# Will this change to a Trainium2 kernel pass its check?

The kernel runs 3 model parts in a row (gptneo, difft, gpt2xl) on the 8 cores of one Trainium2 chip. It is written with Tile and Bass and kept as a source tree under src/, which a build step joins into one file. The check builds it, runs it in the instruction-level simulator with the race detector on, and compares the outputs with a reference. The source before the change passes.

## The change

~~~diff
--- a/src/common/arena.py
+++ b/src/common/arena.py
@@ -22,16 +22,18 @@
         bisect.insort(placed, (at, at + size, born, dies))
         out[name] = at
     return out, max((p[1] for p in placed), default=0)
-def pack(rows, limit=0, tries=80):
+def pack(rows, limit=0, tries=400):
     rng = random.Random(1)
-    weight = {n: (d - b + 1) * size for n, (size, b, d) in rows.items()}
-    best = None
-    for i in range(tries):
-        names = sorted(rows, key=lambda n: (-weight[n] * (rng.uniform(0.3, 1.0) if i else 1.0), n))
-        got = place(rows, names)
-        best = got if best is None or got[1] < best[1] else best
+    names = sorted(rows, key=lambda n: (-(rows[n][2] - rows[n][1] + 1) * rows[n][0], n))
+    best = place(rows, names)
+    for _ in range(tries):
         if best[1] <= limit:
             break
+        got = place(rows, names)
+        best = got if got[1] < best[1] else best
+        top = max(names, key=lambda n: got[0][n] + rows[n][0])
+        at = names.index(top)
+        names.insert(rng.randrange(at) if at else 0, names.pop(at))
     return best
 def spans(order):
     first, last = {"start": -1, "end": len(order)}, {"start": -1, "end": len(order)}
--- a/src/common/ctx.py
+++ b/src/common/ctx.py
@@ -1,4 +1,5 @@
 from src.common.world import ACT, ALU
+LAST = {}
 class Ctx:
     def __init__(self, tc, ins, outs, arena):
         self.tc, self.nc, self.ins, self.outs, self.arena = tc, tc.nc, ins, outs, arena
@@ -21,5 +22,5 @@
         return nc.vector.tensor_scalar(out=out, in0=in_, scalar1=scale, scalar2=bias, op0=ALU.mult, op1=ALU.add)
 def chain(nc, out, pairs, first=True, last=True):
     for i, (lhsT, rhs) in enumerate(pairs):
-        nc.tensor.matmul(out, lhsT=lhsT, rhs=rhs, start=first and i == 0, stop=last and i == len(pairs) - 1)
+        LAST["pe"] = nc.tensor.matmul(out, lhsT=lhsT, rhs=rhs, start=first and i == 0, stop=last and i == len(pairs) - 1)
 
--- a/src/common/partial.py
+++ b/src/common/partial.py
@@ -10,7 +10,7 @@
     return out
 def shaped(ps, act):
     return ps if act.ndim == 2 else ps.rearrange("p (r o) -> p r o", r=act.shape[1])
-def run(k, chunk, w, acts, tiles, name, pieces, on="aav"):
+def run(k, chunk, w, acts, tiles, name, pieces, on="a"):
     nc, a = k.nc, k.arena
     n = chunk.tokens
     per = tiles // pieces
--- a/src/common/rows.py
+++ b/src/common/rows.py
@@ -15,5 +15,6 @@
     width = rows.shape[1]
     whole = nc.dram_tensor(f"{chunk.name}_whole", [chunk.tokens, width], BF16)
     rows_to_root(k, whole[:, :], rows, stream, chunk.blocks)
+    yield
     nc.sync.dma_start(out=out[chunk.span, :], in_=whole[:, :])
 
--- a/src/common/stream.py
+++ b/src/common/stream.py
@@ -1,3 +1,5 @@
+from concourse import mybir
+from src.common.ctx import LAST
 RING = 16
 DESCRIPTOR = 1024
 class Weight:
@@ -12,28 +14,35 @@
 class Ring:
     def __init__(self, tc, name, count=RING):
         self.tc, self.sems, self.turn = tc, [tc.alloc_semaphore(f"{name}{i}") for i in range(count)], 0
-    def send(self, tiles, transfers):
+    def send(self, tiles, transfers, cap=DESCRIPTOR, after=None):
         sem = self.sems[self.turn % len(self.sems)]
         self.turn += 1
-        with self.tc.tile_critical(done={(sem, 16 * len(transfers)): tiles}):
+        with self.tc.tile_critical(done={(sem, 16 * len(transfers)): tiles}) as section:
             for engine, out, src in transfers:
-                engine.dma_start(out=out, in_=src, max_dma_last_dim=DESCRIPTOR).then_inc(sem, 16)
+                engine.dma_start(out=out, in_=src, max_dma_last_dim=cap).then_inc(sem, 16)
+        if after is not None:
+            wait = mybir.DependencyInfo(mybir.DependencyClass.Sync, mybir.DependencyReason.DATA)
+            self.tc.add_manual_dep(section, after.ins.name, wait, reason="a load that starts no earlier, to leave the DMA engines to the exchanges")
 class Stream:
     def __init__(self, k):
         self.k, self.lists, self.ring, self.weights = k, {}, Ring(k.tc, "load"), {}
-    def add(self, name, *sources):
-        self.lists[name] = sources
+    def add(self, name, *sources, turned=False, cap=DESCRIPTOR):
+        self.lists[name] = sources, turned, cap
     def issue(self, name):
         nc, a = self.k.nc, self.k.arena
         tiles, at, each = [], 0, None
+        sources, turned, cap = self.lists.pop(name)
         while f"{name}.{len(tiles)}" in a.table:
             piece = f"{name}.{len(tiles)}"
             tile, (p, kt, _) = a.new(piece), a.table[piece][0]
             each = each or kt
             transfers, col = [], 0
-            for src in self.lists[name]:
+            for src in sources:
                 cols = slice(col, col + src.shape[1])
                 col = cols.stop
+                if turned:
+                    transfers.append((nc.sync, tile[:, :, cols], src.rearrange("(p k) c -> p k c", p=p)[:, at : at + kt, :]))
+                    continue
                 full = min(kt, src.shape[0] // p - at)
                 step = full if src.shape[1] * 2 <= DESCRIPTOR else 1
                 for i in range(0, full, step or 1):
@@ -42,9 +51,8 @@
                 if full < kt:
                     rest = src.shape[0] - (at + full) * p
                     transfers.append((nc.sync, tile[:rest, full, cols], src[(at + full) * p :, :]))
-            self.ring.send([tile], transfers)
+            self.ring.send([tile], transfers, cap, LAST.get("pe"))
             tiles.append(tile)
             at += kt
         self.weights[name] = Weight(tiles, each)
-        del self.lists[name]
 
--- a/src/common/vectors.py
+++ b/src/common/vectors.py
@@ -1,23 +1,22 @@
 from src.common.world import BF16, F32
-ROWS = 3
+ROWS = 2
 TILES = {f"vec_rows{i}": ([128, 128], BF16, "start", "vec.turn") for i in range(ROWS)} | {f"vec_cols{i}": ([128, 128], F32, "start", "end") for i in range(ROWS)}
 class Vectors:
     def __init__(self, k):
         self.k, self.at = k, {}
-    def load(self, ring, tile, sources):
+    def load(self, tile, sources):
         k = self.k
-        rows, r, transfers = k.arena.new(f"vec_rows{tile}"), 0, []
+        rows, r, dma = k.arena.new(f"vec_rows{tile}"), 0, k.nc.gpsimd.dma_start
         k.nc.gpsimd.memset(rows[:], 0.0)
         for name, src in sources.items():
             full, rest = divmod(src.shape[0], 128)
             n = full + (rest > 0)
             self.at[name] = (tile, r, n)
-            transfers.append((k.nc.scalar, rows[r : r + full, :], src[: full * 128].rearrange("(k p) -> k p", p=128)))
+            dma(out=rows[r : r + full, :], in_=src[: full * 128].rearrange("(k p) -> k p", p=128))
             if rest:
-                transfers.append((k.nc.scalar, rows[r + full : r + n, :rest], src[full * 128 :].rearrange("(p k) -> k p", k=1)))
+                dma(out=rows[r + full : r + n, :rest], in_=src[full * 128 :].rearrange("(p k) -> k p", k=1))
             r += n
         assert r <= 128
-        ring.send([rows], transfers)
     def turn(self, tile):
         k = self.k
         ps = k.arena.bank("tp", [128, 128], BF16)
--- a/src/difft/finish.py
+++ b/src/difft/finish.py
@@ -5,10 +5,9 @@
     n = chunk.name
     y = a.new(f"{n}_y")
     yield from total.add_parts(k, f"{n}2", KT, PIECES[letter], a.get(f"{n}_x1"), y)
-    yield
     r = a.new(f"{n}_rows")
     yield from rows.to_rows(k, y[:], r[:], KT)
     if after:
         after(r)
-    rows.to_output(k, chunk, r[:], k.outs[1], n)
+    yield from rows.to_output(k, chunk, r[:], k.outs[1], n)
 
--- a/src/difft/plan.py
+++ b/src/difft/plan.py
@@ -16,7 +16,7 @@
     "d_cos": ([128, 4, 48], BF16, "d.const", every("qkv")),
     "d_sin": ([128, 4, 48], BF16, "d.const", every("qkv")),
     "d_h": ([128, KT, 128], BF16, "dA.qkv", every("qkv"), 2),
-    "d_rope": ([128, 2, 384], F32, "dA.qkv", every("qkv"), 2),
+    "d_rope": ([128, 2, 384], F32, "dA.qkv", every("qkv")),
     "d_qk": ([128, 2 * PAIR, DQ], BF16, "dA.qkv", every("qkv"), 2),
     "d_qT": ([DQ, PAIR, 512], BF16, "dA.qkv", every("attn")),
     "d_kT": ([DQ, PAIR, 512], BF16, "dA.qkv", every("attn")),
--- a/src/difft/proj.py
+++ b/src/difft/proj.py
@@ -7,7 +7,7 @@
     n = chunk.name
     mixT = a.get(f"{n}_mixT")
     acts = [mixT[:, c].rearrange("p r j t -> p (r j t)") for c in range(PAIR)]
-    yield from partial.run(k, chunk, k.w["d_wo"], acts, KT, f"{n}1", PIECES[letter])
+    yield from partial.run(k, chunk, k.w["d_wo"], acts, KT, f"{n}1", PIECES[letter], "av")
 def mid(k, letter, y):
     a, chunk = k.arena, CHUNKS[letter]
     n = chunk.name
--- a/src/gpt2xl/cache.py
+++ b/src/gpt2xl/cache.py
@@ -1,15 +1,18 @@
+from src.common.ctx import LAST
 from src.common.world import BF16
 from src.gpt2xl.config import DH, HEADS, PAIRS, SEQS
 from src.gpt2xl.plan import P
 HALF = SEQS // 2
-def load_keys(k, half):
+def load_keys(k, ring, half):
     src = k.ins[P + "k_past"][half * HALF : (half + 1) * HALF].rearrange("b h s e -> s (b h) e")
-    k.nc.sync.dma_start(out=k.arena.new("x_k")[:], in_=src)
-def load_values(k):
-    t = k.arena.new("x_v")
+    t = k.arena.new("x_k")
+    ring.send([t], [(k.nc.sync, t[:], src)], after=LAST.get("pe"))
+def load_values(k, ring):
+    t, transfers = k.arena.new("x_v"), []
     for b in range(0, SEQS, HALF):
         src = k.ins[P + "v_past"][b : b + HALF].rearrange("b h s e -> s (b h) e")
-        k.nc.sync.dma_start(out=t[:, b * HEADS : (b + HALF) * HEADS, :], in_=src)
+        transfers.append((k.nc.sync, t[:, b * HEADS : (b + HALF) * HEADS, :], src))
+    ring.send([t], transfers, after=LAST.get("pe"))
 def heads_of(j, b):
     at = b * HEADS + 2 * j
     return slice(at, at + (2 if j < PAIRS - 1 else 1))
@@ -17,7 +20,7 @@
     for j in range(PAIRS):
         for b in range(SEQS):
             yield j * SEQS + b, heads_of(j, b)
-def transpose_keys(k):
+def transpose_keys(k, ring):
     nc, a = k.nc, k.arena
     kT = a.new("x_kT")
     view = kT[:].rearrange("p (j b) s -> p j b s", b=SEQS)
@@ -33,6 +36,6 @@
                     nc.tensor.transpose(ps[:wide, j - j0, b, :], raw[:, heads, :].rearrange("s h e -> s (h e)"), a.get("ident")[:])
             k.evac(view[:wide, j0 : pairs.stop, half * HALF : (half + 1) * HALF, :], ps[:wide], on="a")
             if half == 0 and pairs.stop == PAIRS:
-                load_keys(k, 1)
+                load_keys(k, ring, 1)
             yield
 
--- a/src/gptneo/finish.py
+++ b/src/gptneo/finish.py
@@ -11,5 +11,5 @@
     yield
     r = a.new(f"{n}_rows")
     yield from rows.to_rows(k, y[:], r[:], KT)
-    rows.to_output(k, chunk, r[:], k.outs[0], n)
+    yield from rows.to_output(k, chunk, r[:], k.outs[0], n)
 
--- a/src/gptneo/norm.py
+++ b/src/gptneo/norm.py
@@ -2,29 +2,34 @@
 from src.common.rownorm import standardize
 from src.common.world import ALU, BF16, OWN
 from src.gptneo.config import CHUNKS, EPS, KT, WIDTH
-def load(k, ring, blocks=None):
-    for j in range(5) if blocks is None else blocks:
+def load(k, ring, blocks):
+    for j in blocks:
         t = k.arena.new(f"g_x{j}")
-        ring.send([t], [(k.nc.sync, t[:], k.ins["gptneo_x"][j * 128 : (j + 1) * 128, :])])
+        ring.send([t], [(k.nc.sync, t[:], k.ins["gptneo_x"][j * 128 : (j + 1) * 128, :])], cap=4096)
+def load_gains(k, ring):
+    t = k.arena.new("g_gb")
+    ring.send([t], [(k.nc.sync, t[:, i, :], k.ins[f"gptneo_{n}"][:].rearrange("(p k) -> p k", p=128)) for i, n in enumerate(("g_a", "b_a"))])
+    k.nc.scalar.copy(out=k.arena.new("g_gbf")[:], in_=t[:])
 def load_own(k):
     nc, x, t = k.nc, k.ins["gptneo_x"], k.arena.new("g_xown")
-    me = nc.sync.partition_id()
+    me = nc.gpsimd.partition_id()
     for j in range(5):
-        nc.sync.dma_start(out=t[j * OWN : (j + 1) * OWN, :], in_=x[bs.ds(me * OWN + j * 128, OWN), :])
+        nc.gpsimd.dma_start(out=t[j * OWN : (j + 1) * OWN, :], in_=x[bs.ds(me * OWN + j * 128, OWN), :])
+def standard(k, chunk):
+    for j in chunk.range:
+        xn = k.arena.new(f"g_xn{j}")
+        on = "a" if j == chunk.range[-1] else "v"
+        standardize(k, k.arena.get(f"g_x{j}")[:], xn[:], 128, WIDTH, EPS, on, xn[:])
+        yield
 def run(k, chunk):
     nc, a = k.nc, k.arena
-    g, b = k.vec["gptneo_g_a"], k.vec["gptneo_b_a"]
-    rows = []
-    for j in chunk.range:
-        xn = a.new(f"{chunk.name}_xn")
-        standardize(k, a.get(f"g_x{j}")[:], xn[:], 128, WIDTH, EPS, "av"[j != 1], xn[:])
-        rows.append(xn)
-    hT = a.get("g_hT")
+    gb, hT = a.get("g_gbf"), a.get("g_hT")
     for kt in range(KT):
         ps = a.bank(("tp", "at")[kt % 2], [128, chunk.tokens], BF16)
-        for i, xn in enumerate(rows):
-            nc.tensor.transpose(ps[:, i * 128 : (i + 1) * 128], xn[:, kt * 128 : (kt + 1) * 128], a.get("ident")[:])
-        k.evac(hT[:, kt, chunk.span], ps[:], scale=g[:, kt : kt + 1], bias=b[:, kt : kt + 1], on="av"[kt % 2])
+        for i, j in enumerate(chunk.range):
+            xn = a.get(f"g_xn{j}")[:].rearrange("t (p k) -> t k p", k=KT)
+            nc.tensor.transpose(ps[:, i * 128 : (i + 1) * 128], xn[:, kt, :], a.get("ident")[:])
+        k.evac(hT[:, kt, chunk.span], ps[:], scale=gb[:, 0, kt : kt + 1], bias=gb[:, 1, kt : kt + 1], on="av"[kt % 2])
         yield
 def residual(k):
     nc, a = k.nc, k.arena
--- a/src/gptneo/plan.py
+++ b/src/gptneo/plan.py
@@ -3,11 +3,13 @@
 from src.gptneo.config import CHUNKS, DH, HEADS, HIDDEN, KT, MT, PARTS, PIECES, WIDTH
 P = "gptneo_"
 SPEC = {P + n: cut(2, 1) for n in ("w_q", "w_k", "w_v", "w_up")} | {P + n: cut(2, 0) for n in ("w_o", "w_down")} | {P + "b_up": cut(1, 0)}
-VECTORS = ("g_a", "b_a", "b_o", "g_m", "b_m", "b_down", "b_up")
+VECTORS = ("b_o", "g_m", "b_m", "b_down", "b_up")
 COLS = HEADS * DH
 TILES = {
     "g_mean": ([128, 128], F32, "start", "gB.mid"),
-    "g_xown": ([80, WIDTH], BF16, "start", "g.own"),
+    "g_xown": ([80, WIDTH], BF16, "+g_xown", "g.own"),
+    "g_gb": ([128, 2, KT], BF16, "+g_gb", "+g_gb"),
+    "g_gbf": ([128, 2, KT], F32, "+g_gb", "gB.norm"),
     "g_hT": ([128, KT, 640], BF16, "gA.norm", "gB.qkv"),
     "g_qT": ([128, HEADS, 640], BF16, "gA.qkv", "gB.attn"),
     "g_kT": ([128, HEADS, 640], BF16, "gA.qkv", "gB.attn"),
@@ -22,11 +24,12 @@
 TILES |= st.rows("g_wup", [128, KT, HIDDEN], BF16, "gB.up", 4)
 TILES |= st.rows("g_wdown", [128, MT, WIDTH], BF16, ("gB.down", "gC.down"), 4)
 for j in range(5):
-    TILES[f"g_x{j}"] = ([128, WIDTH], BF16, "start", "gA.norm" if j < 2 else "gB.norm")
+    s = "AB"[j >= 2]
+    TILES[f"g_x{j}"] = ([128, WIDTH], BF16, "+g_x01" if j < 2 else "+g_x234", f"g{s}.stat")
+    TILES[f"g_xn{j}"] = ([128, WIDTH], BF16, f"g{s}.stat", f"g{s}.norm")
 for s, c in CHUNKS.items():
     n = c.name
     TILES |= {
-        f"{n}_xn": ([128, WIDTH], BF16, f"{n}.norm", f"{n}.norm", c.blocks),
         f"{n}_res": ([128, c.own, KT], F32, "g.own", "gA.fin" if s == "A" else ("gB.fin", "gC.fin")),
         f"{n}_mixT": ([128, HEADS, 8, c.blocks, 16], BF16, f"{n}.attn", f"{n}.wo"),
         f"{n}_x1": ([128, c.own, KT], F32, f"{n}.mid", f"{n}.mid"),
@@ -42,6 +45,8 @@
     }
     TILES |= partial.rows(f"{n}2", c, KT, PIECES, f"{n}.down", f"{n}.fin")
 def loads(stream, ins):
-    for n in ("w_q", "w_k", "w_v", "w_o", "w_up", "w_down"):
+    for n in ("w_q", "w_k", "w_v"):
+        stream.add("g_" + n.replace("_", ""), ins[P + n], turned=True, cap=4096)
+    for n in ("w_o", "w_up", "w_down"):
         stream.add("g_" + n.replace("_", ""), ins[P + n])
 
--- a/src/gptneo/proj.py
+++ b/src/gptneo/proj.py
@@ -7,7 +7,7 @@
     a, n = k.arena, chunk.name
     mixT = a.get(f"{n}_mixT")
     acts = [mixT[:, h].rearrange("p r j t -> p (r j t)") for h in range(HEADS)]
-    yield from partial.run(k, chunk, k.w["g_wo"], acts, KT, f"{n}1", PIECES)
+    yield from partial.run(k, chunk, k.w["g_wo"], acts, KT, f"{n}1", PIECES, "av")
 def mid(k, chunk):
     nc, a, n = k.nc, k.arena, chunk.name
     res, x1 = a.get(f"{n}_res"), a.new(f"{n}_x1")
--- a/src/order.py
+++ b/src/order.py
@@ -1,44 +1,48 @@
 TEXT = """
-+g_wq +g_wk +g_x +g_wv +g_xown
-gA.norm
-vec.turn
++g_x01 +g_gb +g_wq +g_wk +g_wv +g_x234 +g_xown
+gA.stat gA.norm
+gA.qkv*2 gA.attn*1 gB.stat*1 gA.qkv*1 gA.attn*1 gA.qkv*1 gB.stat*1 gA.qkv*2 gB.stat
 +g_wo +g_wup
-gA.qkv*2 gA.attn*1 gA.qkv*1 gA.attn*1 gA.qkv*3
-gA.attn*1 gB.norm*4 gA.attn*1 gB.norm*4 gA.attn*1 gB.norm*4 gA.attn gB.norm
-g.own d.const
+vec.turn gA.attn*2 gB.norm*5 gA.attn*1 gB.norm*5 gA.attn gB.norm
+g.own
 gA.wo
+gB.qkv*2 gB.attn*1 gB.qkv*1 gA.mid*2 gB.attn*1 gB.qkv*1 gA.mid gB.qkv
 +g_wdown
-gB.qkv*3 gA.mid*2 gB.qkv*1 gB.attn*1 gB.qkv*1 gA.mid gB.attn*1 gB.qkv*1 gB.attn*1 gB.qkv
-gB.attn*1 gA.up*2 gB.attn*1 gA.up*2 gB.attn*1 gA.up*2 gB.attn*1 gA.up*2 gB.attn
+gB.attn*2 gA.up*2 gB.attn*1 gA.up*2 gB.attn*1 gA.up*2 gB.attn*1 gA.up*2 gB.attn
+gB.wo d.const
+gA.up*4
 +d_wqkv +d_wo
-gB.wo
+gA.up*2 gB.mid*1 gA.up gB.mid*1 gA.down*1 gB.mid gA.down*4
 +x_k
-gA.up*6 gB.mid*1 gA.up gA.down*1 gB.mid*1 gA.down*1 gB.mid gA.down
-x.cache*3
-gB.up*4 gA.fin*2 gB.up*2 gA.fin*1 gB.up*2 x.cache*4 gB.up*4 dA.qkv*1 gB.up*2 dA.qkv gB.up
+gA.down
+gB.up*4 gA.fin*2 gB.up*2 gA.fin*1 gB.up*2 x.cache*2 gB.up*2 x.cache*2 gB.up*2 dA.qkv*1 gB.up*2 dA.qkv gB.up
 +d_wgu
-dA.attn*1 gB.down*1 gA.fin dA.attn*1 gB.down*2 dA.attn*1 gB.down*1 x.cache*2 dA.attn gB.down*1 dA.wo gB.down
-gC.down*2 dA.mid*1 gC.down*1 dA.mid gC.down
-+d_wdown +x_v
-gB.fin*2 x.cache gB.fin*1 dA.up*2 gC.fin*2 dA.up gC.fin*1 dA.down
-gB.fin
-+x_wqkv +x_wo
-dB.qkv*2 dA.fin*1 dB.attn*1 dB.qkv dA.fin dB.attn*1
-dC.qkv gC.fin dB.attn*1
-x.bias
+dA.attn*1 gB.down*1 gA.fin*1 dA.attn*1 gB.down*1 gA.fin*1 dA.attn*1 gB.down*1 x.cache*2 dA.attn gB.down*1 dA.wo gB.down
+gA.fin
++d_wdown
+gC.down*1 dA.mid*1 gC.down*1 dA.mid gC.down
+gB.fin*2 x.cache*2 gB.fin*1
+dA.up*2 gC.fin*2 dA.up gC.fin*1 dA.down
+x.cache gB.fin*1
+dB.qkv*2 dA.fin*1 dB.attn*1 dB.qkv dA.fin*1 dB.attn*1 dC.qkv*1 dA.fin*1 gB.fin*1 dB.attn*1 dC.qkv
++x_wqkv +x_wo x.bias
+gC.fin*1 dC.attn*1 dB.attn*1 gB.fin gC.fin*1 x.qkv*1 dC.attn*1 dB.attn dA.fin dC.attn*1
+dB.wo x.qkv dC.attn gC.fin
++x_v
+dC.wo
 +x_wup
-dC.attn*1 dB.attn*1 x.qkv*1 dC.attn*1 dB.attn x.qkv dC.attn*1
+x.attn*2 dB.mid*2 x.attn*2 dB.mid x.attn*1 dC.mid*1 x.attn*1
 +x_wdown
-dB.wo
-dC.attn
-dC.wo
-x.attn*5 dB.mid*2 x.attn*3 dB.mid x.attn dC.mid*1
-x.wo dC.mid
-dB.up*3 x.up*1 dB.up
-dB.down x.up
-dC.up*2 x.down dC.up
+dC.mid x.attn
+dB.up*2 x.wo dB.up
+dC.up
+dB.down
+dC.down
+x.up
 dB.fin*2
-dC.down
+x.down
+dB.fin*2
+dC.fin*3
 dB.fin
 x.fin
 dC.fin
--- a/src/schedule.py
+++ b/src/schedule.py
@@ -4,29 +4,25 @@
 from src.common.arena import Arena
 from src.common.ctx import Ctx
 from src.common.order import parse, play
-from src.common.stream import Ring, Stream
+from src.common.stream import Stream
 from src.common.vectors import Vectors
 from src.common.world import ENGINES
 from src.difft import enter as d_enter
 from src.difft import plan as d_plan
 from src.gpt2xl import enter as x_enter
 from src.gpt2xl import plan as x_plan
-from src.gptneo import norm as g_norm
 from src.gptneo import plan as g_plan
 BANKS = {"mm": (0, 3, 1), "at": (3, 3, 1), "tp": (6, 2, 1)}
-ORDERED = {ENGINES.PE}
+ORDERED = {ENGINES.PE, ENGINES.Activation, ENGINES.DVE, ENGINES.SP}
 def tables():
     return [consts.TILES, rownorm.TILES, colnorm.TILES, rsqrt.TILES, vectors.TILES, g_plan.TILES, d_plan.TILES, x_plan.TILES]
-def constants(k, ring):
+def constants(k):
     ins = k.ins
-    g_norm.load(k, ring, range(2))
     consts.build(k)
     k.vec = Vectors(k)
     named = lambda layer, names: {layer + n: ins[layer + n] for n in names}
-    k.vec.load(ring, 0, named(g_plan.P, g_plan.VECTORS[:2]))
-    k.vec.load(ring, 1, named(g_plan.P, g_plan.VECTORS[2:]) | named(d_plan.P, d_plan.VECTORS))
-    k.vec.load(ring, 2, named(x_plan.P, x_plan.VECTORS))
-    k.vec.turn(0)
+    k.vec.load(0, named(g_plan.P, g_plan.VECTORS) | named(d_plan.P, d_plan.VECTORS))
+    k.vec.load(1, named(x_plan.P, x_plan.VECTORS))
     consts.averager(k, "g_mean", 2048)
 def run(tc, ins, outs):
     places = parse(order.TEXT)
@@ -40,6 +36,6 @@
             loads(stream, ins)
         stack.enter_context(tc.manual_schedule(engines=ORDERED))
         with tc.nc.named_scope("start"):
-            constants(k, Ring(tc, "first", 10))
+            constants(k)
         play(k, places, stages.make(k, stream))
 
--- a/src/stages.py
+++ b/src/stages.py
@@ -31,6 +31,8 @@
     if what == "fin":
         return g_finish.run(k, letter, lambda: d_enter.Entry(k, letter, handed(k, letter)))
     chunk = G_CHUNKS[letter]
+    if what == "stat":
+        return g_norm.standard(k, chunk)
     if what == "norm":
         return g_norm.run(k, chunk)
     if what == "qkv":
@@ -59,11 +61,11 @@
         return d_mlp.down(k, letter)
     if what == "fin":
         return d_finish.run(k, letter, (lambda rows: x_enter.tokens(k, rows)) if letter == "A" else None)
-def gpt2xl(k, what):
+def gpt2xl(k, stream, what):
     if what == "bias":
         return once(lambda: (x_enter.constants(k), x_enter.biases(k)))
     if what == "cache":
-        return x_cache.transpose_keys(k)
+        return x_cache.transpose_keys(k, stream.ring)
     if what == "qkv":
         return x_enter.run(k)
     if what == "attn":
@@ -77,14 +79,18 @@
     if what == "fin":
         return x_mlp.finish(k)
 def load(k, stream, tile):
-    if tile == "g_x":
+    if tile == "g_x01":
+        return g_norm.load(k, stream.ring, range(2))
+    if tile == "g_x234":
         return g_norm.load(k, stream.ring, range(2, 5))
+    if tile == "g_gb":
+        return g_norm.load_gains(k, stream.ring)
     if tile == "g_xown":
         return g_norm.load_own(k)
     if tile == "x_k":
-        return x_cache.load_keys(k, 0)
+        return x_cache.load_keys(k, stream.ring, 0)
     if tile == "x_v":
-        return x_cache.load_values(k)
+        return x_cache.load_values(k, stream.ring)
     return stream.issue(tile)
 def make(k, stream):
     def stage(name):
@@ -92,11 +98,11 @@
             return once(lambda: load(k, stream, name[1:]))
         head, what = name.split(".")
         if head == "vec":
-            return once(lambda: (k.vec.turn(1), k.vec.turn(2)))
+            return once(lambda: (k.vec.turn(0), k.vec.turn(1)))
         if name == "d.const":
             return once(lambda: d_enter.constants(k))
         if head == "x":
-            return gpt2xl(k, what)
+            return gpt2xl(k, stream, what)
         letter = head[1:]
         return (gptneo if head[0] == "g" else difft)(k, letter, what)
     return stage
~~~

## Review

The diff turns rows.to_output into a generator with a yield before the final copy, puts ACT, DVE and SP in program order, and sends some more loads through one 16-semaphore ring. Who calls to_output, rows_to_root, tokens, Ring and tile_critical, and does each call still run the generator?

~~~text
$ grep -rnE 'to_output|rows_to_root|to_rows|x_enter\.|def tokens|def handed|Ring\(|tile_critical|add_manual_dep|alloc_semaphore|load_own|load_keys|\.load\(' src
src/stages.py:21:def handed(k, letter):
src/stages.py:61:        return d_finish.run(k, letter, (lambda rows: x_enter.tokens(k, rows)) if letter == "A" else None)
src/stages.py:64:        return once(lambda: (x_enter.constants(k), x_enter.biases(k)))
src/stages.py:68:        return x_enter.run(k)
src/stages.py:81:        return g_norm.load(k, stream.ring, range(2, 5))
src/stages.py:83:        return g_norm.load_own(k)
src/stages.py:85:        return x_cache.load_keys(k, 0)
src/gptneo/norm.py:9:def load_own(k):
src/gptneo/finish.py:13:    yield from rows.to_rows(k, y[:], r[:], KT)
src/gptneo/finish.py:14:    rows.to_output(k, chunk, r[:], k.outs[0], n)
src/schedule.py:22:    g_norm.load(k, ring, range(2))
src/schedule.py:26:    k.vec.load(ring, 0, named(g_plan.P, g_plan.VECTORS[:2]))
src/schedule.py:27:    k.vec.load(ring, 1, named(g_plan.P, g_plan.VECTORS[2:]) | named(d_plan.P, d_plan.VECTORS))
src/schedule.py:28:    k.vec.load(ring, 2, named(x_plan.P, x_plan.VECTORS))
src/schedule.py:43:            constants(k, Ring(tc, "first", 10))
src/common/world.py:17:    def tokens(self):
src/common/stream.py:14:        self.tc, self.sems, self.turn = tc, [tc.alloc_semaphore(f"{name}{i}") for i in range(count)], 0
src/common/stream.py:18:        with self.tc.tile_critical(done={(sem, 16 * len(transfers)): tiles}):
src/common/stream.py:23:        self.k, self.lists, self.ring, self.weights = k, {}, Ring(k.tc, "load"), {}
src/common/rows.py:1:from src.common.exchange import rows_to_root
src/common/rows.py:3:def to_rows(k, y, rows, tiles):
src/common/rows.py:13:def to_output(k, chunk, rows, out, stream):
src/common/rows.py:17:    rows_to_root(k, whole[:, :], rows, stream, chunk.blocks)
src/common/exchange.py:12:def rows_to_root(k, got, sent, stream, blocks):
src/difft/finish.py:10:    yield from rows.to_rows(k, y[:], r[:], KT)
src/difft/finish.py:13:    rows.to_output(k, chunk, r[:], k.outs[1], n)
src/gpt2xl/enter.py:20:def tokens(k, rows):
src/gpt2xl/cache.py:5:def load_keys(k, half):
src/gpt2xl/cache.py:36:                load_keys(k, 1)
~~~

The grep showed that both to_output callers are the two finish files, which the diff converts to yield from, and that stages.py line 61 passes x_enter.tokens as the dA.fin hook. New order runs dA.fin three times before x.qkv. What does tokens write and what does x.qkv read in enter.py?

~~~text
$ cat -n src/gpt2xl/enter.py | sed -n '1,70p'
1	from src.common.ctx import chain
2	from src.common.exchange import gather_tokens, scatter_sequences
3	from src.common.world import ALU, F32
4	from src.gpt2xl.config import COLS, KT, SCALE, TOKENS, WIDTH, rows_of
5	from src.gpt2xl.norm import norm
6	from src.gpt2xl.plan import P
7	def constants(k):
8	    nc, a = k.nc, k.arena
9	    half = a.new("x_half")
10	    nc.gpsimd.memset(half[:], 0.0)
11	    nc.gpsimd.memset(half[:64, 0:1], SCALE)
12	    nc.gpsimd.memset(half[64:, 1:2], SCALE)
13	def biases(k):
14	    nc, a, ins = k.nc, k.arena, k.ins
15	    t = a.new("x_bqkv")
16	    for i, n in enumerate(("b_q", "b_k", "b_v")):
17	        nc.gpsimd.dma_start(out=t[:, i * COLS : (i + 1) * COLS], in_=ins[P + n][:].partition_broadcast(TOKENS))
18	    for t, n in (("x_bo", "b_o"), ("x_bdown", "b_down")):
19	        nc.sync.dma_start(out=a.new(t)[:], in_=ins[P + n][:].partition_broadcast(TOKENS))
20	def tokens(k, rows):
21	    a = k.arena
22	    gather_tokens(k, a.new("x_in")[:, :1536], rows[1::2, :], "x")
23	def run(k):
24	    nc, a = k.nc, k.arena
25	    x, res = a.get("x_in"), a.new("x_res")
26	    nc.vector.tensor_copy(out=x[:, 1536:], in_=x[:, :64])
27	    nc.gpsimd.tensor_tensor(out=res[:], in0=x[:TOKENS], in1=a.get("x_bo")[:], op=ALU.add)
28	    h = norm(k, x[:TOKENS], P + "g_a", P + "b_a")
29	    yield
30	    w, out = k.w["x_wqkv"], a.new("x_qkv")
31	    for lo in range(0, 3 * COLS, 300):
32	        ps = a.bank("mm", [TOKENS, 300], F32)
33	        chain(nc, ps[:], [(h[: rows_of(kt), kt, :], w(kt)[: rows_of(kt), lo : lo + 300]) for kt in range(KT)])
34	        nc.vector.tensor_tensor(out=out[:, lo : lo + 300], in0=ps[:], in1=a.get("x_bqkv")[:, lo : lo + 300], op=ALU.add)
35	        yield
36	    mine = a.new("x_mine")
37	    nc.gpsimd.memset(mine[:, 3 * WIDTH :], 0.0)
38	    scatter_sequences(k, mine[:, : 3 * WIDTH], out[:], "x")
~~~

enter.py lines 20-26 showed that tokens, the dA.fin hook, makes x_in with a.new and gathers into it, and that x.qkv fetches x_in with a.get, reads it and overwrites columns from 1536. Hazards named so far: the hook late for x.qkv, a mistimed final copy after the new yield in to_output, and exchanges in a changed queue order. How do rows_to_root and gather_tokens of src/common/exchange.py wait and on which engine?

~~~text
$ cat -n src/common/exchange.py | sed -n '1,75p'
1	from src.common.world import GROUPS
2	def _send(k, got, sent, stream, **pattern):
3	    sync = got if got.ndim > 1 else got.unsqueeze(1)
4	    with k.tc.collective(replica_groups=GROUPS, shared_outs=[sync], sems=1, stream=stream) as cc:
5	        (recv,) = cc.sems
6	        inc = cc.remote_dma_broadcast_einops(got, sent, remote_sem=recv, **pattern)
7	        cc.wait_inc(recv, inc, acquire=[sync])
8	def all_gather(k, got, sent, stream):
9	    _send(k, got, sent, stream, repeat="R p f -> S p R f")
10	def all_to_all(k, got, sent, stream):
11	    _send(k, got, sent, stream, rearrange="R p S f -> S p R f")
12	def rows_to_root(k, got, sent, stream, blocks):
13	    _send(k, got, sent, stream, repeat="R (j t) d -> S (j R t) d", sizes={"j": blocks})
14	def gather_tokens(k, got, sent, stream):
15	    _send(k, got, sent, stream, repeat="R t d -> S (R t) d")
16	def scatter_sequences(k, got, sent, stream):
17	    _send(k, got, sent, stream, rearrange="R (S b) (q c) -> S b (q R c)", sizes={"q": 3})
18	def gather_columns(k, got, sent, stream):
19	    _send(k, got, sent, stream, repeat="R p c -> S p (R c)")
~~~

exchange.py lines 2-19 showed every exchange as a collective with one semaphore and an acquire on its output; they do not name the waiting engine. The diff adds add_manual_dep on a tile_critical section and reuses its ring semaphores. Where does the library define these, DependencyReason, and the collective?

~~~text
$ grep -rnE 'def (tile_critical|add_manual_dep|collective|manual_schedule|wait_inc|_?critical\w*|_?tile_critical\w*|remote_dma_broadcast_einops|_?done\w*|_?manual\w*)\b|class (DependencyInfo|DependencyClass|DependencyReason|TileCritical\w*|\w*Critical\w*)' lib/concourse
(library or docs, not printed)
~~~

The grep gave src-independent definitions in lib/concourse/tile_rust.pyi near lines 667, 675 and 849 and mybir.pyi near 734. Before those, the hook of dA.fin has to be placed: enter.py line 25 fetches x_in at x.qkv. How many yields does to_rows hold ahead of it, in rows.py, which the diff also edits?

~~~text
$ cat -n src/common/rows.py | sed -n '1,19p'
1	from src.common.exchange import rows_to_root
2	from src.common.world import BF16
3	def to_rows(k, y, rows, tiles):
4	    nc, a = k.nc, k.arena
5	    own = y.shape[1]
6	    for m0 in range(0, tiles, 8):
7	        n = min(8, tiles - m0)
8	        ps = a.bank("tp", [own, n * 128], BF16)
9	        for i in range(n):
10	            nc.tensor.transpose(ps[:, i * 128 : (i + 1) * 128], y[:, :, m0 + i], a.get("ident")[:])
11	        k.evac(rows[:, m0 * 128 : (m0 + n) * 128], ps, on="a")
12	        yield
13	def to_output(k, chunk, rows, out, stream):
14	    nc = k.nc
15	    width = rows.shape[1]
16	    whole = nc.dram_tensor(f"{chunk.name}_whole", [chunk.tokens, width], BF16)
17	    rows_to_root(k, whole[:, :], rows, stream, chunk.blocks)
18	    nc.sync.dma_start(out=out[chunk.span, :], in_=whole[:, :])
~~~

rows.py lines 6-12 showed one yield per 8 tiles, the last one after the last evacuation, so the hook needs one further resumption. With steps dA.fin*1, *1, *1 ahead of x.qkv*1, what yields does add_parts add, what are PIECES and KT of difft, and how do play and once count steps?

~~~text
$ grep -rnE '^def add_parts|^    for (piece|i|p|part|t|lo|at) in|^ *yield|^PIECES|^KT\b|^KT =|, KT|def (play|once|parse|every)|next\(|count|KeyError|def get|def new|raise|assert' src/common
src/common/partial.py:7:    for i in range(pieces):
src/common/partial.py:19:    for piece in range(pieces):
src/common/partial.py:31:            yield
src/common/arena.py:29:    for i in range(tries):
src/common/arena.py:45:    for part in tables:
src/common/arena.py:47:            assert name not in table, name
src/common/arena.py:52:            assert first[born] <= end, name
src/common/arena.py:59:        assert self.high <= CAPACITY, f"arena: {self.high} bytes of {CAPACITY}"
src/common/arena.py:63:    def new(self, name):
src/common/arena.py:68:    def get(self, name):
src/common/arena.py:71:        first, count, each = self.banks[group]
src/common/arena.py:72:        flat = self.ps.tile([128, each * BANK // 4], F32, name=f"ps_{group}", tag=group, bufs=count, offset=first * BANK)
src/common/spread.py:6:    for i in range(pieces):
src/common/spread.py:15:    def new(self, piece):
src/common/total.py:3:def add_parts(k, name, tiles, pieces, res, out, then=None):
src/common/total.py:6:    for piece in range(pieces):
src/common/total.py:14:        yield
src/common/stream.py:13:    def __init__(self, tc, name, count=RING):
src/common/stream.py:14:        self.tc, self.sems, self.turn = tc, [tc.alloc_semaphore(f"{name}{i}") for i in range(count)], 0
src/common/order.py:1:def parse(text):
src/common/order.py:8:def play(k, order, stages):
src/common/order.py:14:            count = 0
src/common/order.py:15:            while n is None or count < n:
src/common/order.py:17:                    next(live[stage])
src/common/order.py:21:                count += 1
src/common/order.py:23:        assert g is None or next(g, "done") == "done", f"order: {stage} is not finished"
src/common/rows.py:12:        yield
src/common/consts.py:12:    for t in (ident, ident32):
src/common/vectors.py:19:        assert r <= 128
src/common/pipeline.py:9:        yield
~~~

The listing showed one yield per piece in add_parts (total.py line 14), and to_rows yields per 8 tiles, so the hook likely comes no earlier than the fourth dA.fin step while the new order gives three before x.qkv*1; KT, PIECES and play's full body remain. What do Arena.new and Arena.get do for a tile fetched before it is made?

~~~text
$ cat -n src/common/arena.py | sed -n '1,76p'
1	import bisect
2	import math
3	import random
4	from concourse import mybir
5	from src.common.world import F32
6	ALIGN = 32
7	BANK = 2048
8	CAPACITY = 212_800
9	def size_of(shape, dtype, bufs):
10	    per = math.prod(shape[1:]) * mybir.dt.size(dtype)
11	    return (per + ALIGN - 1) // ALIGN * ALIGN * bufs
12	def place(rows, names):
13	    placed, out = [], {}
14	    for name in names:
15	        size, born, dies = rows[name]
16	        at = 0
17	        for off, end, b, d in placed:
18	            if b <= dies and born <= d:
19	                if off - at >= size:
20	                    break
21	                at = max(at, end)
22	        bisect.insort(placed, (at, at + size, born, dies))
23	        out[name] = at
24	    return out, max((p[1] for p in placed), default=0)
25	def pack(rows, limit=0, tries=80):
26	    rng = random.Random(1)
27	    weight = {n: (d - b + 1) * size for n, (size, b, d) in rows.items()}
28	    best = None
29	    for i in range(tries):
30	        names = sorted(rows, key=lambda n: (-weight[n] * (rng.uniform(0.3, 1.0) if i else 1.0), n))
31	        got = place(rows, names)
32	        best = got if best is None or got[1] < best[1] else best
33	        if best[1] <= limit:
34	            break
35	    return best
36	def spans(order):
37	    first, last = {"start": -1, "end": len(order)}, {"start": -1, "end": len(order)}
38	    for i, (stage, _) in enumerate(order):
39	        first.setdefault(stage, i)
40	        last[stage] = i
41	    return first, last
42	def rows_of(order, tables):
43	    first, last = spans(order)
44	    table, rows = {}, {}
45	    for part in tables:
46	        for name, (shape, dtype, born, dies, *rest) in part.items():
47	            assert name not in table, name
48	            bufs = rest[0] if rest else 1
49	            table[name] = (shape, dtype, bufs)
50	            end = max(last[d] for d in (dies if isinstance(dies, tuple) else (dies,)))
51	            rows[name] = (size_of(shape, dtype, bufs), first[born], end)
52	            assert first[born] <= end, name
53	    return table, rows
54	class Arena:
55	    def __init__(self, tc, order, tables, banks):
56	        self.tc, self.banks, self.last = tc, banks, {}
57	        self.table, rows = rows_of(order, tables)
58	        self.offsets, self.high = pack(rows, CAPACITY)
59	        assert self.high <= CAPACITY, f"arena: {self.high} bytes of {CAPACITY}"
60	    def open(self, stack):
61	        self.sb = stack.enter_context(self.tc.tile_pool(name="arena", bufs=1))
62	        self.ps = stack.enter_context(self.tc.psum_pool(name="banks", bufs=1))
63	    def new(self, name):
64	        shape, dtype, bufs = self.table[name]
65	        tile = self.sb.tile(list(shape), dtype, name=name, tag=name, bufs=bufs, offset=self.offsets[name])
66	        self.last[name] = tile
67	        return tile
68	    def get(self, name):
69	        return self.last[name] if name in self.last else self.new(name)
70	    def bank(self, group, shape, dtype):
71	        first, count, each = self.banks[group]
72	        flat = self.ps.tile([128, each * BANK // 4], F32, name=f"ps_{group}", tag=group, bufs=count, offset=first * BANK)
73	        if dtype != F32:
74	            flat = flat[:].bitcast(dtype)
75	        flat = flat[: shape[0], : math.prod(shape[1:])]
76	        if len(shape) == 2:
~~~

The earlier grep showed the yield of add_parts at total.py line 14 but left the difft constants unread, and the number of dA.fin steps before the hook turns on them. What are KT, PIECES and WIDTH in the config files, and which table lines give the lifetimes of x_in, dA_rows, dA_y and x_res?

~~~text
$ grep -rnE '^(KT|PIECES|WIDTH|DQ|PAIR)\b|^[A-Z, ]*KT.* = |"x_in"|x_res"|_rows"|_y"|PIECES =' src
src/stages.py:22:    return k.arena.get(f"g{letter}_y")[:, OWN if letter == "A" else 0 :, :D_KT]
src/gptneo/config.py:2:WIDTH, KT = 2048, 16
src/gptneo/config.py:9:PIECES = 2
src/gptneo/plan.py:40:        f"{n}_y": ([128, c.own, KT], BF16, f"{n}.fin", f"d{s}.mid"),
src/gptneo/plan.py:41:        f"{n}_rows": ([c.own, WIDTH], BF16, f"{n}.fin", f"{n}.fin"),
src/gptneo/finish.py:7:    y = a.new(f"{n}_y")
src/gptneo/finish.py:12:    r = a.new(f"{n}_rows")
src/difft/config.py:2:WIDTH, KT = 1536, 12
src/difft/config.py:3:PAIR, DQ, DV = 2, 96, 192
src/difft/config.py:7:PIECES = {"A": 1, "B": 2, "C": 1}
src/difft/plan.py:42:        f"{n}_y": ([128, c.own, KT], BF16, f"{n}.fin", f"{n}.fin"),
src/difft/plan.py:43:        f"{n}_rows": ([c.own, WIDTH], BF16, f"{n}.fin", f"{n}.fin"),
src/difft/finish.py:6:    y = a.new(f"{n}_y")
src/difft/finish.py:9:    r = a.new(f"{n}_rows")
src/gpt2xl/config.py:1:WIDTH, KT, PAD = 1600, 13, 13 * 128
src/gpt2xl/mlp.py:8:    m, w, y = a.new("x_mix"), k.w["x_wo"], a.new("x_y")
src/gpt2xl/mlp.py:17:    res, w, hid, b = a.get("x_res"), k.w["x_wup"], a.new("x_hid"), k.vec["gpt2xl_b_up"]
src/gpt2xl/mlp.py:43:    parts, s, res, out = a.get("x_parts"), a.new("x_sum"), a.get("x_res"), a.new("x_out")
src/gpt2xl/plan.py:19:    "x_in": ([64, WIDTH], BF16, "dA.fin", "x.qkv"),
src/gpt2xl/plan.py:20:    "x_res": ([TOKENS, WIDTH], F32, "x.qkv", "x.fin"),
src/gpt2xl/plan.py:40:    "x_y": ([TOKENS, COLS], BF16, "x.wo", "x.wo"),
src/gpt2xl/enter.py:22:    gather_tokens(k, a.new("x_in")[:, :1536], rows[1::2, :], "x")
src/gpt2xl/enter.py:25:    x, res = a.get("x_in"), a.new("x_res")
~~~

Arena.get at arena.py line 69 makes a fresh tile silently when none exists, KT is 12 and PIECES["A"] is 1, so dA.fin yields once plus ceil(12/8) = 2 times before its hook. Do parse and play in order.py count dA.fin*1 as exactly one next, confirming three steps cannot reach the hook?

~~~text
$ cat -n src/common/order.py | sed -n '1,25p'
1	def parse(text):
2	    out = []
3	    for line in text.strip().split("\n"):
4	        for word in line.split("#")[0].split():
5	            stage, _, n = word.partition("*")
6	            out.append((stage, int(n) if n else None))
7	    return out
8	def play(k, order, stages):
9	    live = {}
10	    for stage, n in order:
11	        with k.nc.named_scope(stage.lstrip("+")):
12	            if stage not in live:
13	                live[stage] = stages(stage)
14	            count = 0
15	            while n is None or count < n:
16	                try:
17	                    next(live[stage])
18	                except StopIteration:
19	                    live[stage] = None
20	                    break
21	                count += 1
22	    for stage, g in live.items():
23	        assert g is None or next(g, "done") == "done", f"order: {stage} is not finished"
~~~

Arena.get at arena.py line 69 silently makes x_in when the hook has not run, so the first access inside that tile would be the vector read at enter.py line 26. Does the library refuse a tile that is read before any write at build time, or does the simulator report it, and in which files?

~~~text
$ grep -rnE 'uninit|unwritten|never written|before (it is|being|any) writ|read.before.writ|no writer|not been written|without (a )?writ' lib/concourse
(library or docs, not printed)
~~~

order.py lines 14-21 count one next per step, and the library search showed a default-on uninitialized-read check at bass_interp_rust.pyi lines 453-465. The new manual dependency of stream.py could still fail the build first. Does the manual dependency at tile_rust.pyi line 675, found by the earlier search, accept the section object and an instruction name?

~~~text
$ cat -n lib/concourse/tile_rust.pyi | sed -n '660,720p'
(library or docs, not printed)
~~~

The stub lines 671-682 did not show what the section object is. Left open: the 16 ring semaphores reused by more loads. What does tile_critical near line 849 say of done counts, reuse and the yielded section?

~~~text
$ cat -n lib/concourse/tile_rust.pyi | sed -n '826,880p'
(library or docs, not printed)
~~~

The stub at tile_rust.pyi lines 849-855 gave tile_critical's signature with done and a guard as result; it did not show how a reused semaphore is counted or what the guard yields, so both stay open. The decisive hazard rests on lines read: does the run report x_in as read while unwritten at x.qkv?

## Verdict

1. The change reorders the stages, drops a yield in src/difft/finish.py, makes to_output yield, and moves some loads to one ring.
2. x_in is written by tokens (enter.py lines 20-22), run as the dA.fin hook after to_rows. The old order finished dA.fin before x.qkv, so x_in was filled.
3. play (order.py lines 14-21) does one next per step. add_parts yields once per piece (total.py line 14) and PIECES["A"] is 1; to_rows yields per 8 of KT = 12 tiles, so twice. Three steps thus end at the last to_rows yield; the hook needs a fourth.
4. The new order has three dA.fin*1 before x.qkv*1; the final dA.fin comes after it. The dropped yield removes one step, which is not enough.
5. x.qkv calls a.get("x_in") (enter.py line 25). Arena.get (arena.py line 69) creates the missing tile silently, so no KeyError. Line 26 copies columns 0 to 63, which nothing wrote in that tile. The gather later fills a second x_in that x.qkv no longer reads.
6. The simulator stub says that unwritten bytes, or another tensor's, raise by default, so the result is a bad read.
7. Open: counts on reused ring semaphores, the section type given to add_manual_dep, arena size, and exchange order. Step 5 weighs most, since its lines are complete.

Forecast: bad read.

## The check

~~~text
tile_stack_gptneo_difft_gpt2xl.py: 45 modules, 1492 lines
E   concourse.bass_interp.WorkerFailure: Worker process crashed during simulation: 1 (exit code 1), 2 (exit code 1), 3 (exit code 1), 4 (exit code 1), 5 (exit code 1), 6 (exit code 1), 7 (exit code 1), 8 (exit code 1)
E   Worker 1 raised RuntimeError: Attempt to read data for sbuf tensor x_in_3196 (id: 293) accessed memory that's potentially conflicting with
E     - g_wdown.3_1050 (debug: Some(OpDebugInfo(OpDebugInfoData { op_name: None, tensorizer_id: None, filename: Some("tile_stack_gptneo_difft_gpt2xl.py"), lineno: Some(106), bass_funcname: Some("common_arena__Arena.new"), kernel_name: Some("test_tile_stack_gptneo_difft_gpt2xl:timed_kernel/g_wdown"), 
E    [len(self.mem_ids) = 396]
E   caused by RuntimeError: in instruction I-3198: OpDebugInfo(OpDebugInfoData { op_name: None, tensorizer_id: None, filename: Some("tile_stack_gptneo_difft_gpt2xl.py"), lineno: Some(1046), bass_funcname: Some("gpt2xl_enter__run"), kernel_name: Some("test_tile_stack_gptneo_difft_gpt2xl:timed_kernel/x.qkv"), 
E   (The other workers' errors are in this exception's `raised`, and on stderr.)
1 failed
~~~

## Finding the cause

The message names x_in in I-3198 at x.qkv, with bytes last written through g_wdown.3, which fits the lazy tile of Arena.get. Which words of src/order.py as it now stands carry dA.fin and x.qkv, and in what order of lines?

~~~text
$ grep -rnE 'dA\.fin|x\.qkv|dA\.down|x\.bias' src/order.py
25:dA.up*2 gC.fin*2 dA.up gC.fin*1 dA.down
27:dB.qkv*2 dA.fin*1 dB.attn*1 dB.qkv dA.fin*1 dB.attn*1 dC.qkv*1 dA.fin*1 gB.fin*1 dB.attn*1 dC.qkv
28:+x_wqkv +x_wo x.bias
29:gC.fin*1 dC.attn*1 dB.attn*1 gB.fin gC.fin*1 x.qkv*1 dC.attn*1 dB.attn dA.fin dC.attn*1
30:dB.wo x.qkv dC.attn gC.fin
~~~

The failing tile is x_in on worker 1, and the summary prints no error text of the other workers. Do all the raised errors in check.log name x_in at x.qkv, or does another tile fail as well?

~~~text
$ grep -rnE 'RuntimeError|Attempt to read|Worker [0-9]+ raised|uninitialized' check.log
17:RuntimeError: in instruction I-3198: OpDebugInfo(OpDebugInfoData { op_name: None, tensorizer_id: None, filename: Some("tile_stack_gptneo_difft_gpt2xl.py"), lineno: Some(1046), bass_funcname: Some("gpt2xl_enter__run"), kernel_name: Some("test_tile_stack_gptneo_difft_gpt2xl:timed_ker
33:RuntimeError: Attempt to read data for sbuf tensor x_in_3196 (id: 293) accessed memory that's potentially conflicting with
37:RuntimeError: in instruction I-3198: OpDebugInfo(OpDebugInfoData { op_name: None, tensorizer_id: None, filename: Some("tile_stack_gptneo_difft_gpt2xl.py"), lineno: Some(1046), bass_funcname: Some("gpt2xl_enter__run"), kernel_name: Some("test_tile_stack_gptneo_difft_gpt2xl:timed_ker
53:RuntimeError: Attempt to read data for sbuf tensor x_in_3196 (id: 293) accessed memory that's potentially conflicting with
57:RuntimeError: in instruction I-3198: OpDebugInfo(OpDebugInfoData { op_name: None, tensorizer_id: None, filename: Some("tile_stack_gptneo_difft_gpt2xl.py"), lineno: Some(1046), bass_funcname: Some("gpt2xl_enter__run"), kernel_name: Some("test_tile_stack_gptneo_difft_gpt2xl:timed_ker
73:RuntimeError: Attempt to read data for sbuf tensor x_in_3196 (id: 293) accessed memory that's potentially conflicting with
77:RuntimeError: in instruction I-3198: OpDebugInfo(OpDebugInfoData { op_name: None, tensorizer_id: None, filename: Some("tile_stack_gptneo_difft_gpt2xl.py"), lineno: Some(1046), bass_funcname: Some("gpt2xl_enter__run"), kernel_name: Some("test_tile_stack_gptneo_difft_gpt2xl:timed_ker
93:RuntimeError: Attempt to read data for sbuf tensor x_in_3196 (id: 293) accessed memory that's potentially conflicting with
97:RuntimeError: in instruction I-3198: OpDebugInfo(OpDebugInfoData { op_name: None, tensorizer_id: None, filename: Some("tile_stack_gptneo_difft_gpt2xl.py"), lineno: Some(1046), bass_funcname: Some("gpt2xl_enter__run"), kernel_name: Some("test_tile_stack_gptneo_difft_gpt2xl:timed_ker
113:RuntimeError: Attempt to read data for sbuf tensor x_in_3196 (id: 293) accessed memory that's potentially conflicting with
117:RuntimeError: in instruction I-3198: OpDebugInfo(OpDebugInfoData { op_name: None, tensorizer_id: None, filename: Some("tile_stack_gptneo_difft_gpt2xl.py"), lineno: Some(1046), bass_funcname: Some("gpt2xl_enter__run"), kernel_name: Some("test_tile_stack_gptneo_difft_gpt2xl:timed_ke
133:RuntimeError: Attempt to read data for sbuf tensor x_in_3196 (id: 293) accessed memory that's potentially conflicting with
[cut]
~~~

The hook's place in the step count depends on the body of the difft finish after the change. Where in src/difft/finish.py does the hook now stand relative to the yields?

~~~text
$ cat -n src/difft/finish.py | sed -n '1,14p'
1	from src.common import rows, total
2	from src.difft.config import CHUNKS, KT, PIECES
3	def run(k, letter, after=None):
4	    a, chunk = k.arena, CHUNKS[letter]
5	    n = chunk.name
6	    y = a.new(f"{n}_y")
7	    yield from total.add_parts(k, f"{n}2", KT, PIECES[letter], a.get(f"{n}_x1"), y)
8	    r = a.new(f"{n}_rows")
9	    yield from rows.to_rows(k, y[:], r[:], KT)
10	    if after:
11	        after(r)
12	    yield from rows.to_output(k, chunk, r[:], k.outs[1], n)
~~~

The step count also rests on the loop of add_parts, of which only lines 3, 6 and 14 were printed. Does src/common/total.py yield exactly once per piece and nowhere else?

~~~text
$ cat -n src/common/total.py | sed -n '1,20p'
1	from src.common.ctx import chain
2	from src.common.world import ALU, F32
3	def add_parts(k, name, tiles, pieces, res, out, then=None):
4	    nc, a = k.nc, k.arena
5	    own, per = out.shape[1], tiles // pieces
6	    for piece in range(pieces):
7	        got = a.get(f"{name}_got{piece}")
8	        ps = a.bank("mm", [128, per, own], F32)
9	        chain(nc, ps.rearrange("p m t -> p (m t)"), [(a.get("ident")[:], got[:, r, :]) for r in range(8)])
10	        ms = slice(piece * per, (piece + 1) * per)
11	        nc.vector.tensor_tensor(out=out[:, :, ms], in0=ps.rearrange("p m t -> p t m"), in1=res[:, :, ms], op=ALU.add)
12	        if then:
13	            then(ms)
14	        yield
~~~

total.py line 14 yields once per piece and finish.py lines 9-11 run the hook only when to_rows is exhausted, and the printed part of check.log repeats the x_in error text and names no other tensor as the one read. Does x.qkv read a filled x_in once the third dA.fin entry takes two steps?

The message names x_in, read in gpt2xl_enter run at x.qkv while its bytes were last written through g_wdown.3. dA.fin yields once in add_parts (total.py line 14, PIECES["A"] = 1) and twice in to_rows (KT = 12, 8 tiles a step), so three steps stop at the last to_rows yield and the hook of finish.py line 11 needs a fourth. The changed src/order.py gives one dA.fin step at each of three places in line 27, then x.qkv*1 in line 29 before the closing dA.fin. At x.qkv, Arena.get (the tile being absent) made an empty x_in, and enter.py line 26 read it. The order change that put x.qkv*1 ahead of the fourth step set it off; the old order finished dA.fin first.

~~~diff
--- a/src/order.py
+++ b/src/order.py
@@ -24,7 +24,7 @@
 gB.fin*2 x.cache*2 gB.fin*1
 dA.up*2 gC.fin*2 dA.up gC.fin*1 dA.down
 x.cache gB.fin*1
-dB.qkv*2 dA.fin*1 dB.attn*1 dB.qkv dA.fin*1 dB.attn*1 dC.qkv*1 dA.fin*1 gB.fin*1 dB.attn*1 dC.qkv
+dB.qkv*2 dA.fin*1 dB.attn*1 dB.qkv dA.fin*1 dB.attn*1 dC.qkv*1 dA.fin*2 gB.fin*1 dB.attn*1 dC.qkv
 +x_wqkv +x_wo x.bias
 gC.fin*1 dC.attn*1 dB.attn*1 gB.fin gC.fin*1 x.qkv*1 dC.attn*1 dB.attn dA.fin dC.attn*1
 dB.wo x.qkv dC.attn gC.fin
~~~

The fourth dA.fin step now creates x_in and issues its gather before x.qkv*1, so the x_in error should go, and the final copy to the output stays for the later dA.fin. The check likely passes; a later fault hidden by this one remains possible.

~~~text
tile_stack_gptneo_difft_gpt2xl.py: 45 modules, 1492 lines
Relative error of output 0 in the simulator: 4.206e-03
Relative error of output 1 in the simulator: 5.975e-03
Relative error of output 2 in the simulator: 7.247e-03
1 passed
~~~

## Why

In the changed src/order.py, three single dA.fin steps stand before x.qkv*1. One yield of add_parts (PIECES["A"] is 1) and two of to_rows (12 tiles, 8 a step) use them up, so the hook that calls tokens in src/gpt2xl/enter.py, due in the fourth step, had not run. Arena.get then made an x_in whose columns 0 to 63 nothing had written, and the simulator stopped at x.qkv on bytes last written through g_wdown.3. Changing the third dA.fin*1 to dA.fin*2 alone made the check pass. That step also starts the exchange of to_output, so the run does not separate the two, but the message names x_in. In these runs the check failed where the dA.fin step holding the hook came after the first x.qkv step, and passed where it came before.

Read before the verdict: src/gpt2xl/enter.py:1-70, src/common/exchange.py:1-75, src/common/rows.py:1-19, src/common/arena.py:1-76, src/common/order.py:1-25, lib/concourse/tile_rust.pyi:660-720, lib/concourse/tile_rust.pyi:826-880.
